# Will this change to a Trainium2 kernel pass its check?

The kernel runs 3 model parts in a row (dcn, ernie, nllbd) on the 8 cores of one Trainium2 chip. It is written with Tile and Bass and kept as a source tree under src/, which a build step joins into one file. The check builds it, runs it in the instruction-level simulator with the race detector on, and compares the outputs with a reference. The source before the change passes.

## The change

~~~diff
--- a/src/plan.py
+++ b/src/plan.py
@@ -6,26 +6,26 @@
 from src.nllbd import plan as nllbd
 LONG = [
     ("dcn.in", 0, 8), ("dcn.c0", 8, 13), ("dcn.d1", 12, 22), ("dcn.d2", 21, 36), ("dcn.c1", 25, 36),
-    ("dcn.d3", 35, 40), ("dcn.c2", 39, 52), ("ernie.norm", 51, 63), ("nllbd.mem", 60, 65), ("ernie.qkv.a", 62, 74),
-    ("ernie.attn.a", 71, 77), ("ernie.o.a", 74, 79), ("ernie.x1.a", 76, 88), ("ernie.up.a", 85, 98),
-    ("ernie.down.a", 95, 101), ("ernie.out.a", 98, 108), ("nllbd.in", 105, 123), ("nllbd.qkv", 120, 125),
-    ("nllbd.attn", 122, 131), ("nllbd.o", 128, 137), ("nllbd.cq", 134, 151), ("nllbd.cattn", 148, 157),
-    ("nllbd.co", 154, 164), ("nllbd.up", 161, 176), ("nllbd.down", 173, 179), ("nllbd.out", 176, 182),
-    ("end", 181, 182),
+    ("dcn.d3", 35, 40), ("dcn.c2", 39, 52), ("ernie.norm", 51, 63), ("nllbd.mem", 60, 65), ("ernie.qkv.a", 62, 72),
+    ("ernie.attn.a", 69, 76), ("ernie.o.a", 73, 78), ("ernie.x1.a", 75, 87), ("ernie.up.a", 84, 97),
+    ("ernie.down.a", 94, 99), ("ernie.out.a", 96, 106), ("nllbd.in", 103, 122), ("nllbd.qkv", 119, 124),
+    ("nllbd.attn", 121, 129), ("nllbd.o", 126, 135), ("nllbd.cq", 132, 150), ("nllbd.cattn", 147, 156),
+    ("nllbd.co", 153, 162), ("nllbd.up", 159, 175), ("nllbd.down", 172, 177), ("nllbd.out", 174, 180),
+    ("end", 180, 180),
 ]
 NORMS = [
-    ("ernie.x1.b", 102, 136), ("ernie.x1.c", 133, 182),
+    ("ernie.x1.b", 101, 134), ("ernie.x1.c", 131, 180),
 ]
 ENDS = [
-    ("ernie.out.b", 157, 172), ("ernie.out.c", 169, 184), ("end.fill", 181, 182),
+    ("ernie.out.b", 155, 170), ("ernie.out.c", 167, 183), ("end.fill", 180, 180),
 ]
 ATTENTION = [
-    ("ernie.attn.e", 74, 87), ("ernie.attn.b", 84, 99), ("ernie.o.b", 96, 111), ("ernie.attn.c", 108, 132),
-    ("ernie.o.c", 129, 182),
+    ("ernie.attn.e", 73, 86), ("ernie.attn.b", 83, 97), ("ernie.o.b", 94, 109), ("ernie.attn.c", 106, 130),
+    ("ernie.o.c", 127, 180),
 ]
 LIGHT = [
-    ("ernie.qkv.e", 62, 77), ("ernie.qkv.b", 74, 87), ("ernie.qkv.c", 84, 111), ("nllbd.ckv", 108, 125),
-    ("ernie.up.b", 122, 149), ("ernie.down.b", 146, 160), ("ernie.up.c", 157, 167), ("ernie.down.c", 164, 182),
+    ("ernie.qkv.e", 62, 76), ("ernie.qkv.b", 73, 86), ("ernie.qkv.c", 83, 109), ("nllbd.ckv", 106, 124),
+    ("ernie.up.b", 121, 148), ("ernie.down.b", 145, 158), ("ernie.up.c", 155, 165), ("ernie.down.c", 162, 180),
 ]
 STAGES = [Stage(*s, chain) for chain, stages in enumerate((LONG, NORMS, ENDS, ATTENTION, LIGHT)) for s in stages]
 FIRST, LAST = "dcn.in", "end"
~~~

## Review

The diff moves start and end ticks of stages in src/plan.py, in the lists LONG, NORMS, ENDS, ATTENTION and LIGHT, and sets end and end.fill to 180 to 180. What does src/plan.py hold around those lists?

~~~text
$ cat -n src/plan.py | sed -n '1,70p'
1	from dataclasses import replace
2	from src.common import consts
3	from src.common.arena import Stage
4	from src.dcn import plan as dcn
5	from src.ernie import plan as ernie
6	from src.nllbd import plan as nllbd
7	LONG = [
8	    ("dcn.in", 0, 8), ("dcn.c0", 8, 13), ("dcn.d1", 12, 22), ("dcn.d2", 21, 36), ("dcn.c1", 25, 36),
9	    ("dcn.d3", 35, 40), ("dcn.c2", 39, 52), ("ernie.norm", 51, 63), ("nllbd.mem", 60, 65), ("ernie.qkv.a", 62, 74),
10	    ("ernie.attn.a", 71, 77), ("ernie.o.a", 74, 79), ("ernie.x1.a", 76, 88), ("ernie.up.a", 85, 98),
11	    ("ernie.down.a", 95, 101), ("ernie.out.a", 98, 108), ("nllbd.in", 105, 123), ("nllbd.qkv", 120, 125),
12	    ("nllbd.attn", 122, 131), ("nllbd.o", 128, 137), ("nllbd.cq", 134, 151), ("nllbd.cattn", 148, 157),
13	    ("nllbd.co", 154, 164), ("nllbd.up", 161, 176), ("nllbd.down", 173, 179), ("nllbd.out", 176, 182),
14	    ("end", 181, 182),
15	]
16	NORMS = [
17	    ("ernie.x1.b", 102, 136), ("ernie.x1.c", 133, 182),
18	]
19	ENDS = [
20	    ("ernie.out.b", 157, 172), ("ernie.out.c", 169, 184), ("end.fill", 181, 182),
21	]
22	ATTENTION = [
23	    ("ernie.attn.e", 74, 87), ("ernie.attn.b", 84, 99), ("ernie.o.b", 96, 111), ("ernie.attn.c", 108, 132),
24	    ("ernie.o.c", 129, 182),
25	]
26	LIGHT = [
27	    ("ernie.qkv.e", 62, 77), ("ernie.qkv.b", 74, 87), ("ernie.qkv.c", 84, 111), ("nllbd.ckv", 108, 125),
28	    ("ernie.up.b", 122, 149), ("ernie.down.b", 146, 160), ("ernie.up.c", 157, 167), ("ernie.down.c", 164, 182),
29	]
30	STAGES = [Stage(*s, chain) for chain, stages in enumerate((LONG, NORMS, ENDS, ATTENTION, LIGHT)) for s in stages]
31	FIRST, LAST = "dcn.in", "end"
32	GROUPS = [*dcn.GROUPS, *ernie.GROUPS, *nllbd.GROUPS]
33	LANDING = "dcn.in"
34	LANDINGS = [s.name for s in (*dcn.landings(LANDING), *ernie.landings(LANDING), *nllbd.landings(LANDING))]
35	def slots():
36	    shared = [*consts.slots(FIRST, LAST, "ernie.qkv.c", "ernie.norm"), *(slot for group in GROUPS for slot in group.slots())]
37	    return shared + dcn.slots() + dcn.landings(LANDING) + ernie.slots() + ernie.landings(LANDING) + nllbd.slots() + nllbd.landings(LANDING)
38	def loads():
39	    d, e, n = dcn.loads(), ernie.loads(), nllbd.loads()
40	    held = lambda event, *groups: [replace(load, after=event) for group in groups for load in group]
41	    return [
42	        *d["c0"], *d["cols"],
43	        *held("dcn.x", d["d1"][:1]), *d["d1"][1:], *d["d2"][:1], *d["c1"], *d["two"], *d["d2"][1:], *d["d3"], *d["rows"][:1], *d["c2"], *d["rows"][1:],
44	        *e["cols"], *e["rope"], *n["vectors"][:1], *n["vectors"][2:], *e["heads"], *n["memory"],
45	        *held("ernie.hT.all.a", e["out"], n["vectors"][1:2], e["up"], e["down"]),
46	        *held("ernie.h2T.all.a", n["narrow"], n["out"]),
47	        *held("nllbd.in", n["mlp"]),
48	    ]
~~~

Lines 30 to 37 show each tuple becoming a Stage of src/common/arena.py with its chain number, and slots gathered by stage names; they do not show what the two numbers mean. How does src/common/arena.py use start, end and chain to place memory?

~~~text
$ cat -n src/common/arena.py | sed -n '1,80p'
1	from dataclasses import dataclass
2	from src.common.dims import BANK, BANKS, P, size_of
3	ALIGN = 32
4	MARGINS = ((16.0, 20.0), (12.0, 15.0), (8.0, 15.0), (5.0, 12.0), (1.0, 10.0))
5	@dataclass(frozen=True)
6	class Stage:
7	    name: str
8	    start: float
9	    end: float
10	    chain: int = 0
11	@dataclass(frozen=True)
12	class Slot:
13	    name: str
14	    shape: tuple
15	    dtype: object
16	    born: str
17	    dies: str
18	    copies: int = 1
19	    @property
20	    def stride(self) -> int:
21	        n = size_of(self.dtype)
22	        for d in self.shape[1:]:
23	            n *= d
24	        return -(-n // ALIGN) * ALIGN
25	    @property
26	    def nbytes(self) -> int:
27	        return self.stride * self.copies
28	def place(slots: list[Slot], stages: list[Stage], margins=MARGINS[-1]) -> tuple[dict[str, int], int]:
29	    near, far = margins
30	    at = {s.name: (i, s) for i, s in enumerate(stages)}
31	    life = {}
32	    for s in slots:
33	        (a, born), (b, dies) = at[s.born], at[s.dies]
34	        assert s.name not in life and born.start <= dies.end, s.name
35	        life[s.name] = (a, born, b, dies)
36	    def before(x, y) -> bool:
37	        (_, _, end, dies), (start, born, _, _) = x, y
38	        if dies.chain == born.chain:
39	            return end < start and dies.end + near <= born.start
40	        return dies.end + far <= born.start
41	    def apart(x, y) -> bool:
42	        return before(x, y) or before(y, x)
43	    done: list[tuple[int, int, tuple]] = []
44	    offsets = {}
45	    for slot in sorted(slots, key=lambda s: (-s.nbytes, life[s.name][0], life[s.name][2])):
46	        mine = life[slot.name]
47	        busy = sorted((lo, hi) for lo, hi, other in done if not apart(mine, other))
48	        start = 0
49	        for lo, hi in busy:
50	            if start + slot.nbytes <= lo:
51	                break
52	            start = max(start, hi)
53	        offsets[slot.name] = start
54	        done.append((start, start + slot.nbytes, mine))
55	    return offsets, max(hi for _, hi, _ in done)
56	class Ring:
57	    def __init__(self, arena: "Arena", first: int, count: int, more: tuple = ()):
58	        assert first + count <= BANKS
59	        self.arena, self.banks, self.count, self.turn = arena, [*range(first, first + count), *more], count + len(more), 0
60	    def next(self, shape, dtype, name: str = "ps"):
61	        nbytes = size_of(dtype)
62	        for d in shape[1:]:
63	            nbytes *= d
64	        wide = -(-nbytes // BANK)
65	        if self.turn % self.count + wide > self.count:
66	            self.turn = 0
67	        bank = self.banks[self.turn % self.count]
68	        self.turn = (self.turn + wide) % self.count
69	        return self.arena.bank(bank, shape, dtype, name)
70	class Arena:
71	    def __init__(self, sbuf, psum, slots: list[Slot], stages: list[Stage], limit: int):
72	        self.sbuf, self.psum = sbuf, psum
73	        self.slots = {s.name: s for s in slots}
74	        for margins in MARGINS:
75	            self.offsets, self.total = place(slots, stages, margins)
76	            if self.total <= limit:
77	                break
78	        assert self.total <= limit, f"the plan takes {self.total} bytes of a partition, {limit} are there"
79	        self.tiles: dict[tuple[str, int], object] = {}
80	        self.bank_of: dict[str, int] = {}
~~~

Lines 36 to 54 let two slots share bytes when the dying stage's end plus a margin is no later than the other's start; lines 74 to 78 try five margin pairs against a limit, widest first. How does the rest of src/common/arena.py make tiles from the offsets, and does any wait guard a reuse?

~~~text
$ cat -n src/common/arena.py | sed -n '79,135p'
79	        self.tiles: dict[tuple[str, int], object] = {}
80	        self.bank_of: dict[str, int] = {}
81	    def sb(self, name: str, copy: int = 0):
82	        slot = self.slots[name]
83	        copy %= slot.copies
84	        if (name, copy) not in self.tiles:
85	            offset = self.offsets[name] + copy * slot.stride
86	            tile = self.sbuf.tile(list(slot.shape), slot.dtype, offset=offset, name=f"{name.replace('.', '_')}_{copy}")
87	            self.tiles[name, copy] = tile
88	        return self.tiles[name, copy]
89	    def bank(self, bank: int, shape, dtype, name: str):
90	        assert shape[0] <= P
91	        tile = self.psum.tile(list(shape), dtype, offset=bank * BANK, name=name)
92	        self.bank_of[tile[:].tensor.name] = bank
93	        return tile
94	    def ring(self, first: int, count: int, more: tuple = ()) -> Ring:
95	        return Ring(self, first, count, more)
~~~

Lines 81 to 88 make one sbuf.tile at the planned offset on first use and keep it; no wait is set there, so sharing is left to Tile. Hazards: slots newly sharing bytes may race, clobber a live tile, or wait in a cycle, and the limit may be passed. Where is the Arena made, and what releases tiles?

~~~text
$ grep -rnE 'Arena\(|tile_pool|\.release|manual|STAGES|SBUF_LIMIT|limit|add_dep|priority' src
src/schedule.py:28:    with tc.sbuf_pool(name="sbuf", bufs=1) as sbuf, tc.psum_pool(name="psum", bufs=1) as psum, tc.manual_schedule():
src/schedule.py:29:        kit = Kit(tc, ins, outs, sbuf, psum, plan.STAGES, plan.slots(), plan.loads())
src/common/kit.py:5:SBUF_LIMIT = 207 * 1024
src/common/kit.py:16:        self.arena = Arena(sbuf, psum, slots, stages, SBUF_LIMIT)
src/common/arena.py:71:    def __init__(self, sbuf, psum, slots: list[Slot], stages: list[Stage], limit: int):
src/common/arena.py:76:            if self.total <= limit:
src/common/arena.py:78:        assert self.total <= limit, f"the plan takes {self.total} bytes of a partition, {limit} are there"
src/common/stream.py:36:            kit.tc.add_manual_dep(section, self.seen[load.after], sync, reason="load held back for an exchange")
src/common/exchange.py:38:            kit.tc.add_manual_dep(fence.ins, inst.ins.name, sync, reason="sends behind a landed exchange")
src/plan.py:30:STAGES = [Stage(*s, chain) for chain, stages in enumerate((LONG, NORMS, ENDS, ATTENTION, LIGHT)) for s in stages]
~~~

src/schedule.py line 29 and src/common/kit.py line 16 build the Arena with a limit of 207 times 1024 bytes; line 28 of src/schedule.py opens the two pools and then tc.manual_schedule() in one with statement, and that grep showed no release. What order does src/schedule.py emit stages in?

~~~text
$ cat -n src/schedule.py | sed -n '1,80p'
1	from src import plan
2	from src.common import consts, exchange, outputs
3	from src.common.dims import D, SHARE
4	from src.common.kit import Kit
5	from src.common.mm import warm
6	from src.common.vectors import Vectors
7	from src.common.model import PE, POOL
8	from src.common.norms import root
9	from src.common.weave import AFTER, Chain, weave
10	from src.dcn import cross, deep, pairs, tail
11	from src.dcn import enter as dcn_enter
12	from src.ernie import attention, mlp, oproj, qkv, rope
13	from src.ernie import enter as ernie_enter
14	from src.ernie import leave as ernie_leave
15	from src.ernie.config import A, B, C, QUERIES
16	from src.nllbd import attend, columns, memory, narrow
17	from src.nllbd import enter as nllbd_enter
18	from src.nllbd import leave as nllbd_leave
19	from src.nllbd import mlp as nllbd_mlp
20	OUTPUTS = {"out0": (4, SHARE), "out1.a": (1, SHARE // 2), "out1.e": (1, SHARE // 2), "out1.b": (1, SHARE), "out1.c": (1, SHARE)}
21	EXCHANGES = {
22	    "ernie.hT.all.a": 8.0, "ernie.osum.in.a": 6.0, "ernie.h2T.all.a": 5.2, "ernie.part.in.a": 5.2,
23	    "nllbd.in": 5.5, "nllbd.part.in.o": 4.8, "nllbd.x.all.o": 4.8, "nllbd.part.in.co": 4.8, "nllbd.x.all.co": 4.8,
24	    "nllbd.part.in.down": 4.4,
25	}
26	LATE = {"ernie.part.in.b": 8.0, "ernie.part.in.c": 6.5}
27	def run(tc, ins, outs) -> None:
28	    with tc.sbuf_pool(name="sbuf", bufs=1) as sbuf, tc.psum_pool(name="psum", bufs=1) as psum, tc.manual_schedule():
29	        kit = Kit(tc, ins, outs, sbuf, psum, plan.STAGES, plan.slots(), plan.loads())
30	        kit.vec = Vectors(kit, plan.GROUPS)
31	        landings = {name: kit.sb(name)[:] for name in plan.LANDINGS}
32	        landings |= {name: outputs.landing(kit, name, *sizes) for name, sizes in OUTPUTS.items()}
33	        with exchange.opened(kit, landings) as kit.net:
34	            dcn(kit)
35	            kit.exchanges, kit.late, kit.outputs = EXCHANGES, LATE, make_outputs(kit)
36	            weave(kit, chains(kit))
37	            kit.enter("end.fill")
38	            kit.outputs["out1.c"].finish(fence=True)
39	            nllbd_leave.finish(kit)
40	        kit.enter("end")
41	        print("LOG", kit.model.free[PE], [(n, round(t, 1)) for n, t in kit.log])
42	def make_outputs(kit) -> dict:
43	    y0, ya, yb, yc = (kit.sb(name) for name in ("dcn.y", "ernie.y.a", "ernie.y.b", "ernie.y.c"))
44	    half, out = SHARE // 2, lambda name, *args, **more: outputs.Output(kit, name, *args, **more)
45	    every = [
46	        out("out0", y0[:], 0, 0, blocks=4, pieces=4),
47	        out("out1.a", ya[:], 1, 0, part=(1, 2)),
48	        out("out1.e", yb[:half, :], 1, 0, part=(0, 2)),
49	        out("out1.b", yb[half:, :], 1, 1),
50	        out("out1.c", yc[:], 1, 2),
51	    ]
52	    return {o.name: o for o in every}
53	def dcn(kit) -> None:
54	    consts.make(kit)
55	    dcn_enter.load(kit)
56	    kit.enter("dcn.in")
57	    warm(kit, 60)
58	    turns = kit.ring(2, 4)
59	    dcn_enter.turned(kit, turns, 0)
60	    kit.enter("dcn.c0")
61	    tiles = cross.start(kit, kit.ring(0, 2))
62	    dcn_enter.turned(kit, turns, 1)
63	    dcn_enter.own_channels(kit)
64	    kit.vec.turn("dcn.cols", kit.ring(6, 1))
65	    cross.run(kit, 0, tiles)
66	    kit.enter("dcn.d1")
67	    deep.first(kit, kit.ring(2, 4))
68	    kit.net.swapped("dcn.x1T.other", "dcn.h1T.other.0", "dcn.h1T.other.1")
69	    kit.enter("dcn.d2")
70	    sums = deep.start_second(kit, kit.ring(2, 2))
71	    kit.enter("dcn.c1")
72	    cross.run(kit, 1, pairs.banks(kit.ring(0, 2), 4))
73	    deep.second(kit, sums)
74	    kit.enter("dcn.d3")
75	    sums = deep.last(kit, kit.ring(4, 4))
76	    kit.net.swapped("dcn.x2T.other", "dcn.sum.in")
77	    kit.enter("dcn.c2")
78	    root(kit, kit.sb("fence")[:1, 1:2], 1)
79	    tail.cross(kit, kit.ring(0, 4))
80	    tail.total(kit, sums)
~~~

Those lines show kit.enter at stage starts, weave over chains, and a printed LOG of kit.log with times; they do not show what resolves an overlap. What does src/common/kit.py do in enter, log and sb, and does it check the plan's ticks?

~~~text
$ cat -n src/common/kit.py | sed -n '1,80p'
1	from src.common.arena import Arena
2	from src.common.model import Model, Timed
3	from src.common.pipeline import Pipeline
4	from src.common.stream import Stream
5	SBUF_LIMIT = 207 * 1024
6	def whole(tensor):
7	    return tensor[tuple(slice(None) for _ in tensor.shape)]
8	class Kit:
9	    def __init__(self, tc, ins, outs, sbuf, psum, stages, slots, loads):
10	        self.model = Model()
11	        self.tc, self.nc = tc, Timed(tc.nc, self.model)
12	        self.ins = {name: whole(t) for name, t in ins.items()}
13	        self.outs = [whole(t) for t in outs]
14	        self.stages = {s.name for s in stages}
15	        self.entered: set[str] = set()
16	        self.arena = Arena(sbuf, psum, slots, stages, SBUF_LIMIT)
17	        self.model.bank_of = self.arena.bank_of
18	        self.warm_bank_taken = False
19	        self.flags: set[str] = set()
20	        self.stream, self.pipeline = Stream(self, loads), Pipeline(self)
21	        self.sb, self.ring = self.arena.sb, self.arena.ring
22	        self.exchanges: dict[str, float] = {}
23	        self.late: dict[str, float] = {}
24	        self.hooks: dict[str, list] = {}
25	        self.log: list[tuple[str, float]] = []
26	        self.rank = self.tc.nc.sync.partition_id()
27	        self.parity = self.rank % 2
28	        self.rank_dve = self.tc.nc.vector.partition_id()
29	        self.parity_dve = self.rank_dve % 2
30	        self.net = None
31	        self.vec = None
32	    def enter(self, stage: str) -> None:
33	        assert stage in self.stages, stage
34	        self.entered.add(stage)
35	        self.log.append((stage, self.model.now))
36	        self.stream.pump()
37	    def stage(self, name: str, groups):
38	        self.enter(name)
39	        yield from groups
40	        self.flags.add(name)
41	        self.log.append((name + ".end", self.model.now))
42	    def born(self, slot: str) -> bool:
43	        return self.arena.slots[slot].born in self.entered
44	    def event(self, name: str, inst=None) -> None:
45	        self.stream.event(name, inst)
~~~

src/common/kit.py keeps model times in log without comparing them with ticks. By lines 36 to 40 of src/common/arena.py the new ticks flip pairs such as up.a to attn.c (98 to 108, now 97 to 106) at far 10. Which slots are born or die in the moved stages?

~~~text
$ grep -rnE 'Slot\(|Group\(|born|dies' src
src/ernie/plan.py:7:GROUPS = [Group("ernie.cols", {"ernie_g_a": D, "ernie_g_m": D}, "dcn.in", "dcn.c2", "ernie.x1.c")]
src/ernie/plan.py:14:        Slot(at("raw"), (P, n), BF16, at("qkv"), at("qkv"), copies=3),
src/ernie/plan.py:15:        Slot(at("rope"), (P, n), BF16, at("qkv"), at("qkv"), copies=4),
src/ernie/plan.py:16:        *([Slot(at("vT"), (P, n), BF16, at("qkv"), at("qkv"))] if q.keys else []),
src/ernie/plan.py:21:        Slot(at("p"), (P, 1, keys * P), BF16, at("attn"), at("attn"), copies=3),
src/ernie/plan.py:22:        Slot(at("pT"), (P, keys, HEADS, P), BF16, at("attn"), at("attn"), copies=2),
src/ernie/plan.py:23:        Slot(at("sm"), (P, 3, 1), F32, at("attn"), at("attn"), copies=4),
src/ernie/plan.py:29:        Slot(at("mix"), (P, HEADS, CORES, c.share), BF16, first_mix, at("o")),
src/ernie/plan.py:30:        Slot(at("osum"), (P, CORES, KD, c.share), BF16, at("o"), at("x1")),
src/ernie/plan.py:31:        Slot(at("x1T"), (P, KD, c.share), F32, at("x1"), at("out")),
src/ernie/plan.py:32:        Slot(at("x1g"), (P, KD, c.share), F32, at("x1"), at("x1")),
src/ernie/plan.py:33:        Slot(at("sq"), (P, KD, c.share), BF16, at("x1"), at("x1")),
src/ernie/plan.py:34:        Slot(at("ms"), (c.share, 1), F32, at("x1"), at("x1")),
src/ernie/plan.py:35:        Slot(at("diag"), (c.share, c.share), F32, at("x1"), at("x1")),
src/ernie/plan.py:36:        Slot(at("h2T"), (P, KD, c.share), BF16, at("x1"), at("up")),
src/ernie/plan.py:37:        Slot(at("th"), (P, c.tokens), F32, at("up"), at("up"), copies=2),
src/ernie/plan.py:38:        Slot(at("act"), (P, c.tokens), F32, at("up"), at("up"), copies=2),
src/ernie/plan.py:39:        Slot(at("hidT"), (P, KH, c.tokens), BF16, at("up"), at("down")),
src/ernie/plan.py:40:        Slot(at("part"), (P, CORES, KD, c.share), BF16, at("down"), at("out")),
src/ernie/plan.py:41:        Slot(at("yT"), (P, KD, c.share), BF16, at("out"), at("out")),
src/ernie/plan.py:42:        Slot(at("y"), (c.share, D), BF16, at("out"), "end" if c is A else "end.fill"),
src/ernie/plan.py:44:def landings(born: str) -> list[Slot]:
src/ernie/plan.py:45:    out = [Slot(f"ernie.hT.all.{name}", (P, CORES, KD, SHARE), BF16, born, f"ernie.qkv.{last}") for name, last in zip("abc", "ebc")]
src/ernie/plan.py:49:            Slot(at("osum.in"), (P, CORES, KD, c.share), BF16, born, at("x1")),
src/ernie/plan.py:50:            Slot(at("h2T.all"), (P, CORES, KD, c.share), BF16, born, at("up")),
src/ernie/plan.py:51:            Slot(at("part.in"), (P, CORES, KD, c.share), BF16, born, at("out")),
src/ernie/plan.py:59:        *(Slot(f"ernie.hT.{name}", (P, KD, SHARE), BF16, "ernie.norm", "ernie.attn.a") for name in "abc"[:PARTS]),
src/ernie/plan.py:60:        Slot("ernie.wq", (P, KD, HEADS * P), BF16, "dcn.in", qkv),
src/ernie/plan.py:61:        Slot("ernie.wk", (P, KD, P), BF16, "dcn.in", qkv),
src/ernie/plan.py:62:        Slot("ernie.wv", (P, KD, P), BF16, "dcn.in", qkv),
src/ernie/plan.py:63:        Slot("ernie.wo", (P, HEADS, D), BF16, "dcn.c2", f"ernie.o.{C.name}"),
src/ernie/plan.py:64:        Slot("ernie.wg", (P, KD, HIDDEN), BF16, "ernie.norm", f"ernie.up.{C.name}"),
src/ernie/plan.py:65:        Slot("ernie.wu", (P, KD, HIDDEN), BF16, "ernie.norm", f"ernie.up.{C.name}"),
src/ernie/plan.py:66:        Slot("ernie.wd", (P, KH, D), BF16, "dcn.c2", f"ernie.down.{C.name}"),
src/ernie/plan.py:67:        Slot("ernie.cs", (P, 2, BLOCKS, 64), BF16, "dcn.in", "ernie.norm"),
src/ernie/plan.py:68:        Slot("ernie.cs2", (P, 2, BLOCKS, 64, 2), BF16, "dcn.c2", "ernie.norm"),
src/ernie/plan.py:69:        Slot("ernie.cosT", (P, TOKENS), BF16, "ernie.norm", qkv),
src/ernie/plan.py:70:        Slot("ernie.sinT", (P, TOKENS), BF16, "ernie.norm", qkv),
src/ernie/plan.py:71:        Slot("ernie.y0T", (P, KD, MINE), BF16, "ernie.norm", f"ernie.x1.{C.name}"),
src/ernie/plan.py:72:        Slot("ernie.y0g", (P, KD, MINE), F32, "ernie.norm", "ernie.norm"),
(133 lines in all)
~~~

src/ernie/plan.py lines 14 to 72 answer in part: 93 of 133 lines were cut. wq, wk, wv and hT.all.c bear on flips out of qkv.c (111 to 120, now 109 to 119, at far 10) and mix.b on those out of o.b. What do docs say of sbuf tiles at a fixed offset that overlap earlier tiles?

~~~text
$ grep -rnE 'offset=|overlap|manual_schedule' docs
(library or docs, not printed)
~~~

The grep pointed to docs/trainium-docs/programming-models/02-tile.md lines 48 to 65 for offsets and 184 to 194 for manual order; line 48 says Tile itself adds waits at first writes of overlapping tiles. What follows there when an older tile is accessed after a newer one took its bytes?

~~~text
$ cat -n docs/trainium-docs/programming-models/02-tile.md | sed -n '44,72p'
(library or docs, not printed)
~~~

Line 48 says that the first write of a tile with offset= waits for the last use of the tiles written before it on those bytes, so a wrong share may block in manual order; line 62 gives one deadlock case. src/plan.py line 6 imports src.nllbd.plan. Which slots there are born in nllbd.qkv or die in nllbd.in or nllbd.o, the flipped stages?

~~~text
$ cat -n src/nllbd/plan.py | sed -n '1,75p'
1	from src.common.arena import Slot
2	from src.common.dims import BF16, CORES, D, F32, KD, P
3	from src.common.stream import blocks, whole
4	from src.nllbd.columns import SENT
5	from src.common.vectors import Group
6	from src.nllbd.config import HEADS, HIDDEN, MEM_BLOCKS, MEMORY, TOKENS
7	GROUPS = [
8	    Group("nllbd.turned", {f"nllbd_b_{n}": P for n in ("q", "k", "cq", "ck")}, "dcn.in", "ernie.norm", "nllbd.cq"),
9	    Group("nllbd.norms", {**{f"nllbd_{v}_{n}": D for n in "acm" for v in "gb"}, "nllbd_b_up": HIDDEN}, "ernie.qkv.a", "ernie.up.a", "nllbd.up"),
10	    Group("nllbd.rows", {"nllbd_b_cv": P, "nllbd_b_v": P, "nllbd_b_o": P, "nllbd_b_co": P, "nllbd_b_down": P}, "dcn.in", "", "nllbd.out"),
11	]
12	KH = HIDDEN // P
13	def slots() -> list[Slot]:
14	    narrow = {"wq": "qkv", "wk": "qkv", "wv": "qkv", "wcq": "cq", "wck": "ckv", "wcv": "ckv"}
15	    return [Slot(f"nllbd.{n}", (P, KD, P), BF16, "ernie.o.a" if last != "ckv" else "dcn.c2", f"nllbd.{last}") for n, last in narrow.items()] + [
16	        Slot("nllbd.wo", (P, D), BF16, "ernie.o.a", "nllbd.attn"),
17	        Slot("nllbd.wco", (P, D), BF16, "ernie.o.a", "nllbd.cattn"),
18	        Slot("nllbd.wup", (P, KD, HIDDEN), BF16, "ernie.out.a", "nllbd.up"),
19	        Slot("nllbd.wd", (P, KH, D), BF16, "ernie.out.a", "nllbd.down"),
20	        Slot("nllbd.mem", (P, MEM_BLOCKS, D), BF16, "dcn.c2", "nllbd.mem"),
21	        Slot("nllbd.memT", (P, KD, MEMORY), BF16, "nllbd.mem", "nllbd.ckv"),
22	        Slot("nllbd.ckT", (P, MEMORY), BF16, "nllbd.ckv", "nllbd.cattn"),
23	        Slot("nllbd.cv", (P, MEM_BLOCKS, P), BF16, "nllbd.ckv", "nllbd.cattn"),
24	        Slot("nllbd.x", (TOKENS, P), F32, "nllbd.in", "nllbd.out"),
25	        Slot("nllbd.row", (TOKENS, SENT), F32, "nllbd.o", "nllbd.up", copies=2),
26	        Slot("nllbd.stat", (TOKENS, 2, 6), F32, "nllbd.in", "nllbd.qkv"),
27	        Slot("nllbd.mv", (TOKENS, 2), F32, "nllbd.in", "nllbd.up"),
28	        Slot("nllbd.rstd", (TOKENS, 1), F32, "nllbd.in", "nllbd.up"),
29	        Slot("nllbd.h", (TOKENS, D), BF16, "nllbd.in", "nllbd.up"),
30	        Slot("nllbd.hT", (P, KD, TOKENS), BF16, "nllbd.in", "nllbd.up"),
31	        Slot("nllbd.qT", (P, TOKENS), BF16, "nllbd.qkv", "nllbd.cattn"),
32	        Slot("nllbd.kT", (P, TOKENS), BF16, "nllbd.qkv", "nllbd.attn"),
33	        Slot("nllbd.v", (TOKENS, P), BF16, "nllbd.qkv", "nllbd.attn"),
34	        Slot("nllbd.p", (TOKENS, HEADS, MEMORY), BF16, "nllbd.attn", "nllbd.cattn"),
35	        Slot("nllbd.pT", (P, HEADS, MEM_BLOCKS, TOKENS), BF16, "nllbd.attn", "nllbd.cattn"),
36	        Slot("nllbd.sm", (TOKENS, 3, HEADS), F32, "nllbd.attn", "nllbd.cattn"),
37	        Slot("nllbd.mix", (P, TOKENS), BF16, "nllbd.attn", "nllbd.cattn"),
38	        Slot("nllbd.hidT", (P, KH, TOKENS), BF16, "nllbd.up", "nllbd.down"),
39	        Slot("nllbd.part", (TOKENS, D), BF16, "nllbd.attn", "nllbd.out", copies=3),
40	        Slot("nllbd.last", (TOKENS, P), BF16, "nllbd.out", "end"),
41	    ]
42	def landings(born: str) -> list[Slot]:
43	    return [
44	        Slot("nllbd.in", (P, D), BF16, born, "nllbd.qkv"),
45	        *(Slot(f"nllbd.part.in.{name}", (TOKENS, CORES, P), BF16, born, f"nllbd.{last}") for name, last in (("o", "o"), ("co", "co"), ("down", "out"))),
46	        *(Slot(f"nllbd.x.all.{name}", (TOKENS, CORES, SENT), F32, born, f"nllbd.{last}") for name, last in (("o", "cq"), ("co", "up"))),
47	        Slot("nllbd.last.all", (TOKENS, CORES, P), BF16, born, "end"),
48	    ]
49	def loads():
50	    narrow = lambda n: blocks(f"nllbd.w{n}", f"nllbd_w_{n}", KD, 0, P)
51	    mem = lambda kit: kit.ins["nllbd_mem"].rearrange("(b p) d -> p b d", p=P)
52	    memory = [narrow("ck"), narrow("cv"), whole("nllbd.mem", mem)]
53	    return {
54	        "vectors": [g.load() for g in GROUPS],
55	        "memory": memory,
56	        "narrow": [narrow(n) for n in ("q", "k", "v", "cq")],
57	        "out": [whole(f"nllbd.w{n}", lambda kit, n=n: kit.ins[f"nllbd_w_{n}"]) for n in ("o", "co")],
58	        "mlp": [blocks("nllbd.wup", "nllbd_w_up", KD, 0, HIDDEN), blocks("nllbd.wd", "nllbd_w_down", KH, 0, D)],
59	    }
~~~

Lines 13 to 47 show qT, kT and v born in nllbd.qkv, part.in.o dying in nllbd.o and no slot dying in nllbd.in; wq to wcv are born earlier. A capacity hazard lies with the slots dying in up.a against the attn.c and ckv slots. What sizes do the dimension constants of src give, for weighing it?

~~~text
$ grep -rnE '^(D|P|KD|KH|HEADS|HIDDEN|TOKENS|MEMORY|MEM_BLOCKS|CORES|SHARE|SENT|BLOCKS|MINE|PARTS|A|B|C|E|QUERIES|FAN|WIDTH|BANKS?|[A-Z]+, [A-Z, ]+) ?= ' src
src/ernie/config.py:3:PARTS = 3
src/ernie/config.py:4:MINE = PARTS * SHARE
src/ernie/config.py:5:TOKENS = CORES * MINE
src/ernie/config.py:6:BLOCKS = TOKENS // P
src/ernie/config.py:7:HEADS = 2
src/ernie/config.py:9:HIDDEN = 384
src/ernie/config.py:26:A, B, C = Chunk("a", 0, 16), Chunk("b", 16, 48), Chunk("c", 64, 32)
src/ernie/config.py:39:QUERIES = {q.name: q for q in (Queries("a", 0, 0, 16, True), Queries("e", 0, 16, 16, False), Queries("b", 1, 0, 32, True), Queries("c", 2, 0, 32, True))}
src/ernie/mlp.py:6:KH = HIDDEN // P
src/ernie/plan.py:8:KH = HIDDEN // P
src/ernie/enter.py:6:FIRST, REST = slice(0, SHARE), slice(SHARE, MINE)
src/nllbd/config.py:1:TOKENS = 96
src/nllbd/config.py:2:MEMORY = 384
src/nllbd/config.py:3:MEM_BLOCKS = 3
src/nllbd/config.py:4:HEADS = 2
src/nllbd/config.py:6:HIDDEN = 512
src/nllbd/mlp.py:6:KH = HIDDEN // P
src/nllbd/plan.py:12:KH = HIDDEN // P
src/nllbd/columns.py:7:WIDTH = D // QUARTERS
src/nllbd/columns.py:10:SENT = PAIRS + STATS
src/dcn/config.py:1:TOKENS = 128
src/dcn/config.py:2:BLOCKS = 4
src/dcn/config.py:3:HIDDEN = 1024
src/dcn/plan.py:7:KO, KH = OWN // P, HIDDEN // P
src/common/model.py:3:PE, SCALAR, DVE, POOL = "PE", "SCALAR", "DVE", "POOL"
src/common/model.py:6:FAST, SLOW = 1 / 1920, 1 / 1200
src/common/model.py:8:WINDOW, BAR, WINDOWS = 3.413, 3072.0, 3
src/common/dims.py:2:P = 128
src/common/dims.py:3:CORES = 8
src/common/dims.py:5:SHARE = 32
src/common/dims.py:7:D = 1024
src/common/dims.py:8:KD = D // P
src/common/dims.py:9:BANK = 2048
src/common/dims.py:10:BANKS = 8
src/common/weave.py:5:ENOUGH, AVERAGE = 1.3, 1.15
src/common/exchange.py:9:FIXED, RATE = 4.5, 0.14e6
src/plan.py:31:FIRST, LAST = "dcn.in", "end"
~~~

The grep gives D 1024, CORES 8, SHARE 32, TOKENS 768 in ernie and chunks of 16, 48 and 32, so h2T.all.a is 8*8*16*2 = 2048 bytes against 207*1024; the full sum stays open. In the rest of src/schedule.py, do chains put qkv.c and o.b before nllbd.qkv, and nllbd.o before down.b?

~~~text
$ cat -n src/schedule.py | sed -n '81,150p'
81	    tail.norm(kit)
82	    rope.double(kit)
83	    warm(kit, 40)
84	    kit.vec.turn("ernie.cols", kit.ring(3, 1))
85	    kit.model.reset()
86	    tail.finish(kit, sums)
87	def long_chain(kit):
88	    high, stage, landed = kit.ring(6, 2), kit.stage, kit.net.landed
89	    y0, y1a = kit.outputs["out0"], kit.outputs["out1.a"]
90	    kit.hooks = {
91	        "ernie.hT.all.a": [lambda: ernie_enter.gather(kit, 1)],
92	        "ernie.osum.in.a": [lambda: ernie_enter.gather(kit, 2)],
93	        "ernie.h2T.all.a": [lambda: y0.send(2)],
94	        "nllbd.in": [lambda: y0.send(1)],
95	        "nllbd.x.all.o": [y0.send, y1a.send, y1a.own, y0.finish, y1a.finish],
96	    }
97	    yield from stage("ernie.norm", ernie_enter.run(kit, kit.ring(0, 4)))
98	    yield from rope.tables(kit, kit.ring(2, 2))
99	    yield PE, 0.2
100	    kit.vec.turn("nllbd.turned", kit.ring(7, 1))
101	    yield from stage("nllbd.mem", memory.turned(kit, kit.ring(0, 2)))
102	    yield from stage("ernie.qkv.a", qkv.run(kit, high, QUERIES["a"]))
103	    yield from stage("ernie.attn.a", attention.attend(kit, "a", (0,), high, high, high))
104	    yield from stage("ernie.o.a", oproj.run(kit, high, A))
105	    yield from stage("ernie.x1.a", oproj.norm(kit, high, A))
106	    yield PE, 0.2
107	    kit.vec.turn("nllbd.norms", high)
108	    yield from stage("ernie.up.a", mlp.up(kit, high, A))
109	    yield from stage("ernie.down.a", mlp.down(kit, high, A))
110	    y0.own()
111	    yield from stage("ernie.out.a", ernie_leave.run(kit, high, A))
112	    yield from stage("nllbd.in", nllbd_enter.send(kit))
113	    halves, stats = yield from nllbd_enter.begin(kit)
114	    yield from narrow.norm(kit, high, halves, stats, "a")
115	    yield from columns.start(kit)
116	    yield from stage("nllbd.qkv", narrow.qkv(kit, high))
117	    yield from stage("nllbd.attn", attend.own(kit, high))
118	    yield from stage("nllbd.o", residual(kit, high, "o"))
119	    yield from stage("nllbd.cq", narrow.norm(kit, high, *columns.gathered(kit, "o"), "c"))
120	    yield from narrow.cross_q(kit, high)
121	    yield AFTER, "nllbd.ckv"
122	    yield from stage("nllbd.cattn", attend.cross(kit, high))
123	    yield from stage("nllbd.co", residual(kit, high, "co"))
124	    yield from stage("nllbd.up", narrow.norm(kit, high, *columns.gathered(kit, "co"), "m"))
125	    yield from nllbd_mlp.up(kit, high)
126	    yield from stage("nllbd.down", nllbd_mlp.down(kit, high))
127	    ps = yield from columns.bias(kit, high, "down")
128	    yield from stage("nllbd.out", nllbd_leave.run(kit, ps))
129	def residual(kit, ring, name: str):
130	    ps = yield from columns.bias(kit, ring, name)
131	    yield from columns.add(kit, ps, name, kit.sb("nllbd.x")[:])
132	    yield from columns.gather(kit, name)
133	def chains(kit) -> list[Chain]:
134	    some, attends, light = kit.ring(5, 1), kit.ring(0, 3), kit.ring(3, 2)
135	    every = (norm_chain(kit, some), long_chain(kit), end_chain(kit, some), attention_chain(kit, attends), light_chain(kit, light))
136	    return [Chain(rank, groups) for rank, groups in enumerate(every)]
137	def in_warm_bank(kit, name: str, groups):
138	    kit.warm_bank_taken = True
139	    yield from kit.stage(name, groups)
140	    kit.warm_bank_taken = False
141	def norm_chain(kit, ring):
142	    for c in (B, C):
143	        yield from kit.net.landed(f"ernie.osum.in.{c.name}")
144	        yield from in_warm_bank(kit, f"ernie.x1.{c.name}", oproj.norm(kit, ring, c))
145	def end_chain(kit, ring):
146	    landed = kit.net.landed
147	    yield AFTER, "ernie.x1.c"
148	    yield from landed("ernie.part.in.b")
149	    yield from in_warm_bank(kit, "ernie.out.b", ernie_leave.run(kit, ring, B))
150	    for name in ("out1.e", "out1.b"):
~~~

The lines answered in part: long_chain places nllbd.o after nllbd.qkv and out.a, while AFTER at line 121 names nllbd.ckv; the light and attention chains were not printed, so their order against nllbd.qkv stays unseen. Does the changed kernel build within its limit and without a cycle, and match the reference?

## Verdict

1. The diff alters Stage ticks alone. src/common/arena.py lines 36 to 40 and 74 to 78 read them to place slots; src/schedule.py takes its emission order from chains.
2. Before and now, per 02-tile.md line 48, Tile makes a first write wait for the last use of earlier tiles on its bytes. A wrong share would therefore likely end as a cycle, not a race.
3. Cycle hazard. At the last margins (1, 10) new cross-chain shares include qkv.c to nllbd.qkv (109+10 <= 119), o.b to nllbd.qkv (109+10 <= 119) and nllbd.o to down.b (135+10 <= 145). In the LONG chain qkv.a to o.a (72+1 <= 73) opens too, and schedule.py lines 102 to 104 emit those in order. The cross-chain order was not read to the end: open, but ten ticks of slack make a reversal unlikely.
4. Assertion at arena.py line 34: end starts at 180 and ends at 180, so the slot nllbd.last, born in nllbd.out at 174, satisfies it.
5. Capacity hazard, which weighs most: up.a to attn.c and up.a to ckv no longer share (97+10 > 106). h2T.all.a is 2048 bytes of a limit of 207*1024, and wider margins fall back to narrower ones. The total was not computed: open, likely fits.
6. Likely outcome: passes.

Forecast: passes.

## The check

~~~text
tile_stack_dcn_ernie_nllbd.py: 43 modules, 2019 lines
Relative error of output 0 in the simulator: 3.301e-03
Relative error of output 1 in the simulator: 4.540e-03
Relative error of output 2 in the simulator: 5.675e-03
1 passed
~~~

## What the pass rests on

The check answered: the changed kernel builds and passes, with relative errors 3.301e-03, 4.540e-03 and 5.675e-03. By src/common/arena.py lines 36 to 40, the ticks are what keeps slots of different chains apart, because the chains interleave. Does the kernel still build when line 40 compares the list index in place of the ticks and far margin?

Line 40 of src/common/arena.py lets slots of two chains share bytes when the tick at which the first dies, plus far, is no later than the tick at which the second is born. Under tc.manual_schedule() without engines=, as in src/schedule.py line 28, each engine keeps the written order of its own instructions, and Tile adds the waits for data. With the list index alone, a slot dying in LONG may share with one born in another chain while both are live. A first write would then wait for a last use that stands behind it on an engine, likely a cycle at the build.

~~~diff
--- a/src/common/arena.py
+++ b/src/common/arena.py
@@ -37,7 +37,7 @@
         (_, _, end, dies), (start, born, _, _) = x, y
         if dies.chain == born.chain:
             return end < start and dies.end + near <= born.start
-        return dies.end + far <= born.start
+        return end < start
     def apart(x, y) -> bool:
         return before(x, y) or before(y, x)
     done: list[tuple[int, int, tuple]] = []
~~~

Likely a deadlock, found by Tile's scheduler at the build: a first write of a tile should wait for the last use of a tile from another chain that shares its bytes; the 8 cores should never run.

~~~text
tile_stack_dcn_ernie_nllbd.py: 43 modules, 2019 lines
E   concourse.bass_interp.DeadlockException: Deadlock detected!
E   Tile ernie_act_a_0_5589 (needed by I-6631, InstTensorScalarPtr from src/common/model.py:115) is waiting for a slot of tag 'offset=33792 bytes=512 bufs=1 align_bytes=32' of pool 'sbuf' (bufs=1); live tiles on the bytes of that tag's free slots: ernie_sm_b_3_5656.
E   Tile ps_6638 (needed by I-6639, InstMatmult from src/common/model.py:115) is waiting for a slot of tag 'offset=14336 bytes=2048 bufs=1 align_bytes=32' of pool 'psum' (bufs=1); all of that tag's slots are held by ps_5590.
E   If the tiles on a line above must be live at the same time, raise bufs= for their tag or give some of them another tag.
E   If tiles on the same bytes must be live at the same time, give one of them other bytes, for example with offset= or a larger ring window.
Core 0 deadlocked waiting for tile slot ernie_act_a_0_5589 (space=SB, bytes=65536, tag=Some("offset=33792 bytes=512 bufs=1 align_bytes=32_sbuf_95")) in I-6631
Core 0 deadlocked waiting for tile slot ps_6638 (space=PSUM, bytes=262144, tag=Some("offset=14336 bytes=2048 bufs=1 align_bytes=32_psum_98")) in I-6639
(cores stuck: [0]; every core's waits and its program are in check.log)
1 failed
~~~

## Why

The change alters only stage ticks in src/plan.py, which `place` in src/common/arena.py reads to decide which SBUF slots may share bytes. Where one slot dies in another chain than the next is born in, line 40 asks that the first stage's end plus `far` be no later than the second's start. The try put list order there, and Tile's scheduler reported a deadlock at the build: `ernie_act_a_0` waited for bytes on which `ernie_sm_b_3` was live. Their stages, `ernie.up.a` (84 to 97) and `ernie.attn.b` (83 to 97), overlap. The runs do not isolate which margins were chosen or which new shares were used.

With the tick test between chains, the source before the change and the changed kernel passed; with list order there, slots of overlapping stages shared bytes and the build deadlocked.

Read before the verdict: src/plan.py:1-70, src/common/arena.py:1-80, src/common/arena.py:79-135, src/schedule.py:1-80, src/common/kit.py:1-80, docs/trainium-docs/programming-models/02-tile.md:44-72, src/nllbd/plan.py:1-75, src/schedule.py:81-150.
